# Will this change to a Trainium2 kernel pass its check?

The kernel runs 3 model parts in a row (whispe, codegen350, persimmon) on the 8 cores of one Trainium2 chip. It is written with Tile and Bass and kept as a source tree under src/, which a build step joins into one file. The check builds it, runs it in the instruction-level simulator with the race detector on, and compares the outputs with a reference. The source before the change passes.

## The change

~~~diff
--- a/src/codegen350/tables.py
+++ b/src/codegen350/tables.py
@@ -1,30 +1,28 @@
 from src.common.types import BF
 SEMS = ("tb_tp", "tb_ev", "tb_mm", "tb_out")
 def pe_turn(k):
-    k.pe.wait_ge(k.s["ln_ea"], 1)
-    k.pe.wait_ge(k.s["ln_eb"], 1)
     k.pe.wait_ge(k.s["c_ld2"], 16 * 5)
-    out = k.bank[2][:].bitcast(BF)
+    out = k.bank[6][:].bitcast(BF)
     for i, name in enumerate(("cos", "sin")):
         for m in range(4):
             at = 512 * i + 128 * m
             tp = k.pe.transpose(out[0:16, at:at + 128], k.t[name][:, m], k.t["ident"][:])
     tp.then_inc(k.s["tb_tp"], 1)
-def act_turned(k):
-    k.act.wait_ge(k.s["tb_tp"], 1)
-    k.act.wait_ge(k.s["c_pool"], 12)
-    src = k.bank[2][:].bitcast(BF)
-    for i, name in enumerate(("cosT", "sinT")):
-        out = k.t[name][0:16, :].rearrange("a (p m) -> a m p", m=4)
-        k.act.copy(out, src[0:16, 512 * i:512 * i + 512].rearrange("a (m p) -> a m p", m=4)).then_inc(k.s["tb_ev"], 1)
+def act_turned(k, i):
+    if i == 0:
+        k.act.wait_ge(k.s["tb_tp"], 1)
+        k.act.wait_ge(k.s["c_pool"], 12)
+    src = k.bank[6][0:16, 256 * i:256 * i + 256].bitcast(BF)
+    out = k.t[("cosT", "sinT")[i]][0:16, :].rearrange("a (p m) -> a m p", m=4)
+    k.act.copy(out, src.rearrange("a (m p) -> a m p", m=4)).then_inc(k.s["tb_ev"], 1)
 def pe_spread(k):
     spread = k.t["spread"][:].rearrange("p h x i e -> p (h x i e)")
     k.pe.wait_ge(k.s["c_pool"], 19)
     k.pe.wait_ge(k.s["tb_ev"], 2)
-    k.pe.matmul(k.bank[2][:], spread[0:17], k.t["cosT"][0:17, :], start=True, stop=True).then_inc(k.s["tb_mm"], 1)
-    k.pe.matmul(k.bank[3][:], spread[0:16], k.t["sinT"][0:16, :], start=True, stop=True).then_inc(k.s["tb_mm"], 1)
+    k.pe.matmul(k.bank[6][:], spread[0:17], k.t["cosT"][0:17, :], start=True, stop=True).then_inc(k.s["tb_mm"], 1)
+    k.pe.matmul(k.bank[7][:], spread[0:16], k.t["sinT"][0:16, :], start=True, stop=True).then_inc(k.s["tb_mm"], 1)
 def dve_tables(k):
     for i, name in enumerate(("ctab", "stab")):
         k.dve.wait_ge(k.s["tb_mm"], i + 1)
-        k.dve.tensor_copy(k.t[name][:], k.bank[2 + i][:]).then_inc(k.s["tb_out"], 1)
+        k.dve.tensor_copy(k.t[name][:], k.bank[6 + i][:]).then_inc(k.s["tb_out"], 1)
 
--- a/src/common/consts.py
+++ b/src/common/consts.py
@@ -2,7 +2,7 @@
 from src.common.types import ALU, AX
 NEG = -(2.0 ** 100)
 LOADED = (16 * 5, 16 * 10, 16 * 5)
-BANK = (6, 3, 0)
+BANK = (6, 4, 0)
 SEMS = ("c_pool", "c_ld0", "c_ld1", "c_ld2", "c_cols", "c_vec", "c_sel")
 IDENT, FILLED, SHAPED = 2, 12, 19
 def _row(k, queue, dst, name, sem):
--- a/src/main.py
+++ b/src/main.py
@@ -37,12 +37,12 @@
         with tc.tile_critical(name="first", done=done):
             first.emit(k, loads)
             done |= ends.first(k, places)
-        for g in (0, 1):
-            f1.store(k, g)
+        f1.store(k, 0)
         done = {}
         with tc.tile_critical(name="second", done=done):
             second.emit(k, loads)
             done |= ends.second(k)
+        f1.store(k, 1)
         for j in (0, 1):
             f2.store(k, j)
         done = {}
--- a/src/persimmon/plan.py
+++ b/src/persimmon/plan.py
@@ -3,7 +3,7 @@
 PLACES = {
     "own3": Place(B, (128, 8, 32), BF, "hand3", "mlp3"),
     "nall3": Place(B + KB, (128, 8, 8, 32), BF, "hand3", "mlp3"),
-    "hT3": Place(B + 5 * KB, (128, 16, 256), BF, "mlp3", "mlp3"),
+    "hT3": Place(A + 9 * KB, (128, 16, 256), BF, "hand3", "mlp3"),
     "rl0": Place(B + 13 * KB, (128, 256), F32, "mlp3", "mlp3"),
     "rl1": Place(B + 14 * KB, (128, 256), F32, "mlp3", "mlp3"),
     "hid3": Place(B + 15 * KB, (128, 8, 2, 128), BF, "mlp3", "mlp3"),
--- a/src/persimmon/up.py
+++ b/src/persimmon/up.py
@@ -1,6 +1,7 @@
 from src.common.plan import COL
 from src.common.types import ACT, ALU
 from src.persimmon.config import HIDDEN
+BANKS = (6, 7, 4, 5)
 SEMS = ("u3_gb", "u3_mm", "u3_rl", "u3_sq")
 REMOTE = ("r_e6a", "r_e6b")
 def dve_gain(k):
@@ -13,7 +14,13 @@
             out = k.t["hT3"][:, n].rearrange("p (m r i) -> p m r i", m=2, r=8)
             k.dve.tensor_scalar(out, src, vf[:, g + n:g + n + 1], vf[:, b + n:b + n + 1], ALU.mult, ALU.add).then_inc(k.s["u3_gb"], 1)
 def pe(k, tile):
-    out = k.bank[4 + tile % 4][:, 0:256]
+    out = k.bank[BANKS[tile % 4]][:, 0:256]
+    if tile == 0:
+        k.pe.wait_ge(k.s["y0_a"], 1)
+        k.pe.wait_ge(k.s["y0_b"], 1)
+    if tile == 2:
+        k.pe.wait_ge(k.s["y1_a"], 1)
+        k.pe.wait_ge(k.s["y1_b"], 1)
     if tile >= 4:
         k.pe.wait_ge(k.s["u3_sq"], tile - 3)
     for x in range(16):
@@ -27,10 +34,10 @@
     if tile >= 2:
         k.act.wait_ge(k.s["u3_sq"], tile - 1)
     k.act.wait_ge(k.s["u3_mm"], tile + 1)
-    k.act.activation(k.t[f"rl{tile % 2}"][:], k.bank[4 + tile % 4][:, 0:256], ACT.Relu, bias=k.t["vf"][:, b:b + 1]).then_inc(k.s["u3_rl"], 1)
+    k.act.activation(k.t[f"rl{tile % 2}"][:], k.bank[BANKS[tile % 4]][:, 0:256], ACT.Relu, bias=k.t["vf"][:, b:b + 1]).then_inc(k.s["u3_rl"], 1)
 def dve_square(k, tile):
     b = COL["persimmon_b_up"] + tile
     k.dve.wait_ge(k.s["u3_rl"], tile + 1)
     out = k.t["hid3"][:, tile].rearrange("p m t -> p (m t)")
-    k.dve.scalar_tensor_tensor(out, k.bank[4 + tile % 4][:, 0:256], k.t["vf"][:, b:b + 1], k.t[f"rl{tile % 2}"][:], ALU.add, ALU.mult).then_inc(k.s["u3_sq"], 1)
+    k.dve.scalar_tensor_tensor(out, k.bank[BANKS[tile % 4]][:, 0:256], k.t["vf"][:, b:b + 1], k.t[f"rl{tile % 2}"][:], ALU.add, ALU.mult).then_inc(k.s["u3_sq"], 1)
 
--- a/src/schedule/ends.py
+++ b/src/schedule/ends.py
@@ -1,6 +1,6 @@
 from src.common import arena
 SECOND = (
-    "hid2 wd2 wo2 mixT2 part0 part1 land20 land21 land22 land23 sel ones ident bd2 y0 y10 y11 half vf own3 nall3 hT3 hid3 "
+    "hid2 wd2 wo2 mixT2 part0 part1 land20 land21 land22 land23 sel ones ident bd2 y0 y10 y11 half vf x1h x1l land14 land15 bd1 own3 nall3 hT3 hid3 "
     "lm_st lm_mv lm_ve lm_rs lm_nb lm_n wu30 wu31 wu32 wu33 rl0 rl1 wd33"
 )
 THIRD = "hid3 wd30 wd31 wd32 wd33 part0 part1 part2 part3 land30 land31 land32 land33 ones bd3 ident y11 sel y20 y21 got20 got21"
@@ -13,20 +13,21 @@
     return {(k.s[f"p{i}"], v): [k.t[f"part{i}"][:]] for i, v in values.items()}
 def first(k, places):
     t = k.t
-    done = {(k.s["end1"], 4): _all(k, places, "start", "mlp2", but=("land20", "land21", "wd33")) + [k.d["y00"][:, :], k.d["y01"][:, :]]}
+    done = {(k.s["end1"], 4): _all(k, places, "start", "mlp2", but=("land20", "land21", "wd33", "y10", "y11", "hT3")) + [k.d["y00"][:, :]]}
     done |= {(k.s["w8"], 16): [t["wu30"][:]], (k.s["w9"], 16): [t["wu31"][:]], (k.s["w0"], 64): [t["wu32"][:]], (k.s["w1"], 32): [t["wu33"][:]]}
     done |= {(k.s["w2"], 32): [t["wd30"][:]], (k.s["w3"], 32): [t["wd31"][:]], (k.s["w4"], 32): [t["wd32"][:]], (k.s["w5"], 64): [t["wo2"][:]]}
     done |= _parts(k, {0: 32, 1: 32, 2: 32, 3: 32})
-    done |= {(k.s["sent"], 16 * 10): [t["y0"][:], t["own2"][:]]}
+    done |= {(k.s["sent"], 16 * 9): [t["y0"][:], t["own2"][:]]}
     done |= {(k.s["r_hello"], 16): [t["hello"][:]]}
-    done |= {(k.s["r_y00"], 16): [k.d["y00"][:, :]], (k.s["r_y01"], 16): [k.d["y01"][:, :]]}
+    done |= {(k.s["r_y00"], 16): [k.d["y00"][:, :]]}
     return done
 def second(k):
     t = k.t
-    done = {(k.s["end2"], 4): _listed(k, SECOND, range(8)) + [k.d["y10"][:, :], k.d["y11"][:, :]]}
+    done = {(k.s["end2"], 4): _listed(k, SECOND, range(8)) + [k.d[n][:, :] for n in ("y01", "y10", "y11")]}
     done |= {(k.s["w5"], 16): [t["wd33"][:]]}
     done |= _parts(k, {0: 16, 1: 16})
-    done |= {(k.s["sent"], 16 * 4): [t["y10"][:], t["y11"][:]]}
+    done |= {(k.s["sent"], 16 * 5): [t["y0"][:], t["y10"][:], t["y11"][:]]}
+    done |= {(k.s["r_y01"], 16): [k.d["y01"][:, :]]}
     done |= {(k.s["r_y10"], 16): [k.d["y10"][:, :]], (k.s["r_y11"], 16): [k.d["y11"][:, :]]}
     return done
 def third(k):
--- a/src/schedule/first.py
+++ b/src/schedule/first.py
@@ -50,8 +50,7 @@
     k.pool.wait_ge(k.s["r_e4b"], 16)
     for q in (4, 5):
         mlp.pool_part(k, q, f"e3{q}", f"land1{q}")
-    for g in (0, 1):
-        f1.pool_collect(k, g)
+    f1.pool_collect(k, 0)
     for q in (6, 7):
         mlp.pool_part(k, q, f"e5{m2.PIECES[q][0]}", f"land2{m2.PIECES[q][0]}")
 def dve(k):
@@ -72,8 +71,8 @@
     n1.lift(k, 5)
     consts.dve_sel(k)
     q1.dve_values(k, 1)
+    consts.dve_columns(k, 1)
     a1.dve(k)
-    consts.dve_columns(k, 1)
     u0, u1 = o1.NORM
     own.dve_stats(k, u0)
     own.dve_moments(k, u0)
@@ -86,11 +85,12 @@
     own.dve_lift(k, u1)
     o1.dve_low(k, 1)
     consts.dve_columns(k, 2)
-    tb.dve_tables(k)
     for g in (0, 1):
         mlp.dve_gain(k, m1.FFN[g])
     for q in range(4):
         mlp.dve_part(k, q, m1.BANKS[q][1])
+        if q == 2:
+            tb.dve_tables(k)
     q2.dve_pads(k)
     own.dve_stats(k, HAND2)
     own.dve_moments(k, HAND2)
@@ -102,7 +102,6 @@
     for n in (0, 1):
         q2.dve_products(k, n)
     q2.dve_values(k)
-    f1.dve_rows(k)
     a2.dve(k)
     for q in (6, 7):
         mlp.dve_part(k, q, m2.PIECES[q][1][1])
@@ -126,22 +125,24 @@
     own.act_keep(k, u1)
     own.act_scale(k, u1)
     own.act_lift(k, u1)
-    tb.act_turned(k)
     for tile in range(4):
         mlp.act_gelu(k, m1.FFN[0], tile)
     for q in range(4):
         mlp.act_part(k, q, m1.BANKS[q][0])
-    for tile in range(4):
+        if q < 2:
+            tb.act_turned(k, q)
+    for tile in (0, 1):
         mlp.act_gelu(k, m1.FFN[1], tile)
     own.act_keep(k, HAND2)
     own.act_scale(k, HAND2)
     own.act_lift(k, HAND2)
+    for tile in (2, 3):
+        mlp.act_gelu(k, m1.FFN[1], tile)
     for q in (4, 5):
         mlp.act_part(k, q, m1.BANKS[q][0])
+    q2.act_values(k)
     for n in (0, 1):
         q2.act_turned(k, n)
-    q2.act_values(k)
-    f1.act_rows(k)
     a2.act(k)
     for tile in range(4):
         mlp.act_gelu(k, m2.FFN, tile)
@@ -162,24 +163,25 @@
     n1.pe_turn(k, 5)
     q1.pe(k, 1)
     q1.pe_values(k, 1)
-    warm.pe(k, 6, 0)
+    k.pe.wait_ge(k.s["q1_vv"], 1)
+    consts.pe_columns(k, 1)
     a1.pe(k)
     k.pe.wait_ge(k.s["a1_mx"], 24)
-    consts.pe_columns(k, 1)
-    o1.pe(k, 0)
+    o1.pe_open(k, 0)
+    a1.pe_last(k, 4)
     o1.pe_open(k, 1)
+    a1.pe_last(k, 5)
+    for i in (0, 1):
+        o1.pe_half(k, 0, i)
     o1.pe_half(k, 1, 0)
-    k.pe.wait_ge(k.s["c_vec"], 3)
     own.pe_turn(k, o1.NORM[0])
     o1.pe_half(k, 1, 1)
+    k.pe.wait_ge(k.s["ln_lo"], 2)
+    consts.pe_columns(k, 2)
     k.pe.wait_ge(k.s["a1_mn"], 6)
     k.pe.wait_ge(k.s["a1_lf"], 6)
     own.pe_turn(k, o1.NORM[1])
-    tb.pe_turn(k)
-    k.pe.wait_ge(k.s["ln_lo"], 2)
-    consts.pe_columns(k, 2)
-    warm.pe(k, 4, 3)
-    tb.pe_spread(k)
+    warm.pe(k, 8, 3)
     big, small = m1.FFN
     k.pe.wait_ge(k.s["ln_lo"], 4)
     k.pe.wait_ge(k.s["ln_ea"], 2)
@@ -190,26 +192,33 @@
             mlp.pe_up(k, big, tile, half)
     k.pe.wait_ge(k.s["w4"], 16)
     k.pe.wait_ge(k.s["ge"], 4)
-    k.pe.wait_ge(k.s["tb_out"], 2)
     k.pe.wait_ge(k.s["c_vec"], 4)
     for q in range(4):
         if q >= 2:
             k.pe.wait_ge(k.s["da"], q - 1)
             k.pe.wait_ge(k.s["db"], q - 1)
         mlp.pe_down(k, big, q, m1.BANKS[q])
-    for tile in range(4):
+        if q == 0:
+            tb.pe_turn(k)
+        if q == 2:
+            tb.pe_spread(k)
+    k.pe.wait_ge(k.s["tb_out"], 2)
+    f1.pe_residual(k, 0)
+    for tile in (0, 1):
         mlp.pe_up(k, small, tile)
-    f1.pe_residual(k, 0)
     f1.pe_sum(k, 0)
+    for tile in (2, 3):
+        mlp.pe_up(k, small, tile)
     k.pe.wait_ge(k.s["da"], 4)
     k.pe.wait_ge(k.s["db"], 4)
+    own.pe_turn(k, HAND2)
     k.pe.wait_ge(k.s["ge"], 8)
     mlp.pe_down(k, small, 0, m1.BANKS[4])
-    own.pe_turn(k, HAND2)
+    warm.pe(k, 3, 4)
     k.pe.wait_ge(k.s["da"], 5)
     k.pe.wait_ge(k.s["db"], 5)
     mlp.pe_down(k, small, 1, m1.BANKS[5])
-    warm.pe(k, 10, 4)
+    warm.pe(k, 3, 4)
     k.pe.wait_ge(k.s["da"], 6)
     k.pe.wait_ge(k.s["db"], 6)
     k.pe.wait_ge(k.s["w5"], 64)
@@ -220,14 +229,10 @@
     for n in (0, 1):
         q2.pe_rotate(k, n)
     q2.pe_values(k)
+    mlp.pe_up(k, m2.FFN, 1)
+    a2.pe_first_scores(k)
     k.pe.wait_ge(k.s["ln_na"], 3)
     k.pe.wait_ge(k.s["ln_nc"], 3)
-    f1.pe_residual(k, 1)
-    f1.pe_sum(k, 1)
-    mlp.pe_up(k, m2.FFN, 1)
-    a2.pe_first_scores(k)
-    k.pe.wait_ge(k.s["y0_a"], 1)
-    k.pe.wait_ge(k.s["y0_b"], 1)
     mlp.pe_up(k, m2.FFN, 2)
     a2.pe_block(k, 0)
     mlp.pe_up(k, m2.FFN, 3)
--- a/src/schedule/second.py
+++ b/src/schedule/second.py
@@ -1,15 +1,17 @@
 from src.codegen350 import finish as f2
 from src.codegen350 import mlp as m2
-from src.common import mlp, stream
+from src.common import mlp, stream, warm
 from src.common import ownnorm as own
 from src.persimmon import up as u3
 from src.schedule.common import end
+from src.whispe import finish as f1
 def pool(k):
     for q in (8, 9):
         mlp.pool_part(k, q, f"e5{m2.PIECES[q][0]}", f"land2{m2.PIECES[q][0]}")
     own.pool_rstd(k, f2.HAND3)
     own.pool_gather_halves(k, f2.HAND3, "e6", "nall3")
     k.pool.wait_ge(k.s["r_e6b"], 16)
+    f1.pool_collect(k, 1)
     for j in (1, 0):
         f2.pool_collect(k, j)
 def dve(k):
@@ -19,8 +21,9 @@
     own.dve_moments(k, f2.HAND3)
     own.dve_scale(k, f2.HAND3)
     own.dve_lift(k, f2.HAND3)
+    f1.dve_rows(k)
+    f2.dve_rows(k)
     u3.dve_gain(k)
-    f2.dve_rows(k)
     for tile in range(8):
         u3.dve_square(k, tile)
 def act(k):
@@ -29,6 +32,7 @@
     own.act_keep(k, f2.HAND3)
     own.act_scale(k, f2.HAND3)
     own.act_lift(k, f2.HAND3)
+    f1.act_rows(k)
     f2.act_rows(k)
     for tile in range(8):
         u3.act_relu(k, tile)
@@ -37,13 +41,14 @@
         m2.pe_down(k, q)
     f2.pe_residual(k, 1)
     f2.pe_sum(k, 1)
-    own.pe_turn(k, f2.HAND3)
     k.pe.wait_ge(k.s["da"], 10)
     k.pe.wait_ge(k.s["db"], 10)
+    f1.pe_residual(k, 1)
+    f1.pe_sum(k, 1)
+    own.pe_turn(k, f2.HAND3)
     f2.pe_residual(k, 0)
     f2.pe_sum(k, 0)
-    k.pe.wait_ge(k.s["y1_a"], 1)
-    k.pe.wait_ge(k.s["y1_b"], 1)
+    warm.pe(k, 8, 1)
     for tile in range(8):
         u3.pe(k, tile)
 def emit(k, loads):
--- a/src/whispe/attention.py
+++ b/src/whispe/attention.py
@@ -1,4 +1,5 @@
 from src.common import softmax as sm
+from src.common import warm
 from src.whispe.config import Attn as C
 SEMS = sm.sems(C)
 def pe(k):
@@ -6,7 +7,10 @@
     k.pe.wait_ge(k.s["q1_vv"], 2)
     k.pe.wait_ge(k.s["q1_pad"], 5)
     sm.pe_scores(k, C, 0)
+    warm.pe(k, 8, 5)
     sm.pe_scores(k, C, 1)
+    warm.pe(k, 5, 5)
+    k.pe.wait_ge(k.s["c_vec"], 3)
     for b in (0, 1, 2):
         sm.pe_rows(k, C, b)
         if b < 2:
@@ -22,9 +26,9 @@
                 sm.pe_mix(k, C, 2 * b - 1)
         if b:
             sm.pe_turn(k, C, 2 * b - 1)
-    for n in (4, 5):
-        sm.pe_mix(k, C, n)
-        sm.pe_turn(k, C, n)
+def pe_last(k, n):
+    sm.pe_mix(k, C, n)
+    sm.pe_turn(k, C, n)
 def dve(k):
     for n in (0, 1, 2, 3):
         sm.dve_max(k, C, n)
--- a/src/whispe/plan.py
+++ b/src/whispe/plan.py
@@ -30,8 +30,8 @@
         "mixR10": Place(_b + 1536, (128, 8, 64), BF, "attn1", "out1"),
         "mixR11": Place(_b + 2560, (128, 8, 32), BF, "attn1", "out1"),
         "xo": Place(_b + 3 * KB, (96, 1024), BF, "start", "out1"),
-        "x1h": Place(_b + 5 * KB, (96, 1024), BF, "out1", "hand2"),
-        "x1l": Place(_b + 7 * KB, (96, 1024), BF, "out1", "hand2"),
+        "x1h": Place(_b + 5 * KB, (96, 1024), BF, "out1", "hand3"),
+        "x1l": Place(_b + 7 * KB, (96, 1024), BF, "out1", "hand3"),
         "ln_n": Place(_b + 9 * KB, (96, 1024), BF, "out1", "hand2"),
         "own10": Place(_b + 11 * KB, (128, 8, 64), BF, "out1", "mlp1"),
         "own11": Place(_b + 12 * KB, (128, 8, 32), BF, "out1", "mlp1"),
@@ -45,6 +45,6 @@
         "ln_rs": Place(_b + 31 * KB + 128, (96, 8), F32, "out1", "hand2"),
         "ln_nb": Place(_b + 31 * KB + 160, (96, 8), F32, "out1", "hand2"),
     }
-    | {f"land1{q}": Place(_b + 32 * KB + 2 * KB * q, (128, 1024), BF, "mlp1", "hand2") for q in range(6)}
+    | {f"land1{q}": Place(_b + 32 * KB + 2 * KB * q, (128, 1024), BF, "mlp1", "hand2" if q < 4 else "hand3") for q in range(6)}
 )
 
~~~

## Review

The change moves PSUM banks, arena places and the order of the engines. Which files does src/ hold, so that the places, semaphores and orders can be followed?

~~~text
$ wc -l src/*
     1 src/NAME
   112 src/bringup/base.py
    98 src/bringup/l1.py
   115 src/bringup/l2.py
    63 src/bringup/l3.py
   206 src/build.py
    30 src/codegen350/attention.py
    31 src/codegen350/config.py
    34 src/codegen350/finish.py
    13 src/codegen350/mlp.py
    29 src/codegen350/plan.py
    53 src/codegen350/qkv.py
    29 src/codegen350/tables.py
    40 src/common/arena.py
    64 src/common/consts.py
     9 src/common/ctx.py
    12 src/common/exchange.py
    66 src/common/mlp.py
    76 src/common/ownnorm.py
    40 src/common/plan.py
     9 src/common/sems.py
   106 src/common/softmax.py
    25 src/common/stream.py
     7 src/common/types.py
     4 src/common/warm.py
    53 src/main.py
    13 src/persimmon/config.py
    22 src/persimmon/down.py
    30 src/persimmon/finish.py
    14 src/persimmon/plan.py
    35 src/persimmon/up.py
    24 src/schedule/common.py
    38 src/schedule/ends.py
   248 src/schedule/first.py
    55 src/schedule/second.py
    31 src/schedule/third.py
    46 src/whispe/attention.py
    35 src/whispe/config.py
    41 src/whispe/finish.py
    28 src/whispe/fold.py
     9 src/whispe/mlp.py
    63 src/whispe/norm_in.py
    45 src/whispe/outproj.py
    49 src/whispe/plan.py
    45 src/whispe/qkv.py
  2196 total
~~~

The change swaps the bank of the step 1 column turns from 3 to 4. Which semaphores do the column functions of src/common/consts.py wait on and raise?

~~~text
$ cat -n src/common/consts.py | sed -n '1,64p'
1	from src.common.plan import STEP, VECTORS
2	from src.common.types import ALU, AX
3	NEG = -(2.0 ** 100)
4	LOADED = (16 * 5, 16 * 10, 16 * 5)
5	BANK = (6, 3, 0)
6	SEMS = ("c_pool", "c_ld0", "c_ld1", "c_ld2", "c_cols", "c_vec", "c_sel")
7	IDENT, FILLED, SHAPED = 2, 12, 19
8	def _row(k, queue, dst, name, sem):
9	    queue.dma_start(dst, k.ins[name].rearrange("(o n) -> o n", o=1)).then_inc(k.s[sem], 16)
10	def _vectors(k, queue, step):
11	    for name, parts, cols, first in VECTORS[step]:
12	        at = first - STEP[step]
13	        _row(k, queue, k.t[f"vrow{step}"][:, 128 * at:128 * (at + parts * cols)], name, f"c_ld{step}")
14	def act_early(k):
15	    _vectors(k, k.act, 0)
16	    _row(k, k.act, k.t["bv"][:], "whispe_b_v", "c_ld0")
17	def sp_late(k):
18	    _vectors(k, k.sp, 1)
19	    for dst, name in (("bo", "whispe_b_o"), ("bd1", "whispe_b_down"), ("bd2", "codegen350_b_down"), ("bd3", "persimmon_b_down")):
20	        _row(k, k.sp, k.t[dst][:], name, "c_ld1")
21	    _vectors(k, k.sp, 2)
22	def sp_angles(k):
23	    for name in ("cos", "sin"):
24	        k.sp.dma_start(k.t[name][:], k.ins["codegen350_" + name].rearrange("(p m) d -> p m d", p=128)).then_inc(k.s["c_ld2"], 16)
25	def pe_columns(k, step):
26	    k.pe.wait_ge(k.s[f"c_ld{step}"], LOADED[step])
27	    for name, parts, cols, first in VECTORS[step]:
28	        for x in range(parts * cols):
29	            h, j, at = x // cols, x % cols, first - STEP[step]
30	            row = k.t[f"vrow{step}"][:, 128 * (at + h * cols):128 * (at + h * cols + cols)]
31	            mm = k.pe.matmul(k.bank[BANK[step]][:, at + x:at + x + 1], row[:, j::cols], k.t["ones"][0:1, 0:1], start=True, stop=True)
32	    mm.then_inc(k.s["c_cols"], 1)
33	def dve_columns(k, step):
34	    bank = k.bank[BANK[step]]
35	    k.dve.wait_ge(k.s["c_cols"], step + 1)
36	    k.dve.tensor_copy(k.t["vf"][:, STEP[step]:STEP[step + 1]], bank[:, 0:STEP[step + 1] - STEP[step]]).then_inc(k.s["c_vec"], 1)
37	    if step == 0:
38	        k.dve.tensor_copy(k.t["vb"][:], bank[:, 8:16]).then_inc(k.s["c_vec"], 1)
39	def pool_ident(k):
40	    s = k.s["c_pool"]
41	    k.pool.memset(k.t["ident"][:], 1.0).then_inc(s, 1)
42	    k.pool.wait_ge(s, 1)
43	    k.pool.affine_select(k.t["ident"][:], k.t["ident"][:], [[-1, 128]], ALU.is_equal, 0.0, base=0, channel_multiplier=1).then_inc(s, 1)
44	def pool_fill(k):
45	    t, s = k.t, k.s["c_pool"]
46	    for name, value in (("half", -0.5), ("ones", 1.0), ("sel", 0.0), ("seltmp", 1.0), ("mask", 0.0), ("maskT", 0.0), ("spread", 1.0)):
47	        k.pool.memset(t[name][:], value).then_inc(s, 1)
48	    k.pool.memset(t["swap"][:, :, 0], -1.0).then_inc(s, 1)
49	    k.pool.memset(t["swap"][:, :, 1], 1.0).then_inc(s, 1)
50	    k.pool.memset(t["cosT"][:], 1.0).then_inc(s, 1)
51	def pool_shape(k):
52	    t, s = k.t, k.s["c_pool"]
53	    k.pool.wait_ge(s, FILLED)
54	    k.pool.affine_select(t["seltmp"][:], t["seltmp"][:], [[1, 16], [16, 8]], ALU.is_equal, 0.0, base=0, channel_multiplier=-1).then_inc(s, 1)
55	    for name, sign in (("mask", 1), ("maskT", -1)):
56	        k.pool.affine_select(t[name][:], t[name][:], [[-sign, 128]], ALU.is_ge, NEG, base=0, channel_multiplier=sign).then_inc(s, 1)
57	    for e in (0, 1):
58	        k.pool.affine_select(t["swap"][:, :, e], t["swap"][:, :, e], [[-2, 64]], ALU.is_equal, 0.0, base=e - 1, channel_multiplier=1).then_inc(s, 1)
59	    k.pool.affine_select(t["spread"][:, :, 0], t["spread"][:, :, 0], [[0, 2], [-1, 16], [0, 2]], ALU.is_equal, 0.0, base=0, channel_multiplier=1).then_inc(s, 1)
60	    k.pool.affine_select(t["spread"][:, :, 1], t["spread"][:, :, 1], [[0, 2], [0, 16], [0, 2]], ALU.is_equal, 0.0, base=-16, channel_multiplier=1).then_inc(s, 1)
61	def dve_sel(k):
62	    k.dve.wait_ge(k.s["c_pool"], FILLED + 1)
63	    with k.nc.allow_low_precision("sums of one 1 and zeros"):
64	        k.dve.tensor_reduce(k.t["sel"][:, 80:96], k.t["seltmp"][:], AX.X, ALU.add).then_inc(k.s["c_sel"], 1)
~~~

Which banks do the scores, logits and mixes of the whispe attention use, as set in its configuration?

~~~text
$ cat -n src/whispe/config.py | sed -n '1,35p'
1	T, BLOCKS = 768, 3
2	TILES = 6
3	GROUPS = ((0, 4), (4, 6))
4	ON_DVE = (0, 5)
5	LIFT_DVE = (1, 3, 5)
6	OWN = (64, 32)
7	ROWS = ((0, 64), (64, 96))
8	_ALL = slice(None)
9	_QKV = tuple(("wqkv1", (_ALL, i), f"whispe_w_{n}", "(p k) n -> p k n", dict(p=128), (), (128, 3, 8, 128)) for i, n in enumerate("qkv"))
10	_WO = tuple((f"wo1{h}", _ALL, "whispe_w_o", "(r p) n -> p r n", dict(p=128), (_ALL, slice(4 * h, 4 * h + 4)), (128, 4, 1024)) for h in (0, 1))
11	LOADS = (
12	    (_QKV, "start", "qkv1"),
13	    (_WO[:1], "start", "out1"),
14	    (_WO[1:], "start", "out1"),
15	    ((("wu1", _ALL, "whispe_w_up", "(p k) n -> p k n", dict(p=128), (), (128, 8, 512)),), "start", "hand2"),
16	    ((("wd1", _ALL, "whispe_w_down", "(p f) n -> p f n", dict(p=128), (), (128, 4, 1024)),), "start", "hand2"),
17	)
18	class Attn:
19	    p, layer, causal = "a1", "1", False
20	    tiles = (0, 1, 2, 3, 4, 5)
21	    blocks = (0, 1, 2)
22	    parts = 2
23	    sbanks, lbanks, mbank, tbank = (0, 1, 2, 3), (4, 5), 6, 7
24	    pieces = (((0, 0, 512), (1, 0, 512), (0, 512, 768), (1, 512, 768)),) * 6
25	    runs = tuple((h, tuple((kt, 256 * kt, 0, 256, False) for kt in (2 * a, 2 * a + 1))) for h in (0, 1) for a in (0, 1, 2))
26	    runs = (runs,) * 3
27	    keys = ((0, 1, 2, 3, 4, 5),) * 6
28	    @staticmethod
29	    def column(n, kt):
30	        return 256 * kt + 128 * (n % 2)
31	    @staticmethod
32	    def lifted(k, n):
33	        j, u = n // 2, n % 2
34	        g, at = (0, 32 * j) if j < 2 else (1, 0)
35	        return k.t[f"mixT1{g}"][:, 4 * u:4 * u + 4, at:at + 32], "p (c i) -> p c i", dict(c=4)
~~~

src/whispe/config.py gives banks 0 to 3 for scores, 4 and 5 for logits, 6 for mixes, 7 for turns. Hazards: (a) column writes in bank 4; (b) table work in 6, 7; (c) hT3 moved, x1h, x1l kept longer; (d) f1 rows in second. The change moves calls of own.pe_turn. Which banks, waits and increments do the functions of src/common/ownnorm.py hold?

~~~text
$ cat -n src/common/ownnorm.py | sed -n '1,76p'
1	from typing import NamedTuple
2	from src.common.exchange import gather
3	from src.common.types import ACT, ALU, BF, EPS
4	SEMS = ("ln_x", "ln_st", "ln_ag", "ln_ve", "ln_pw", "ln_hi", "ln_nb", "ln_na", "ln_nc", "ln_tp", "ln_ea", "ln_eb", "ln_lo")
5	class Own(NamedTuple):
6	    u: int
7	    rows: tuple
8	    x: tuple
9	    turned: tuple
10	    keep: str
11	    own: str
12	    scratch: str
13	    @property
14	    def r(self):
15	        return slice(*self.rows)
16	def dve_stats(k, o):
17	    st = k.t[o.scratch + "_st"]
18	    k.dve.wait_ge(k.s["ln_x"], 2 * o.u + 1)
19	    k.dve.bn_stats(st[o.r, 0:6], k.bank[o.x[0]][o.r, :])
20	    k.dve.wait_ge(k.s["ln_x"], 2 * o.u + 2)
21	    k.dve.bn_stats(st[o.r, 6:12], k.bank[o.x[1]][o.r, :]).then_inc(k.s["ln_st"], 1)
22	def dve_moments(k, o):
23	    mv, ve = k.t[o.scratch + "_mv"], k.t[o.scratch + "_ve"]
24	    k.dve.wait_ge(k.s["ln_st"], o.u + 1)
25	    k.dve.bn_aggr(mv[o.r], k.t[o.scratch + "_st"][o.r]).then_inc(k.s["ln_ag"], 1)
26	    k.dve.wait_ge(k.s["ln_ag"], o.u + 1)
27	    k.dve.tensor_scalar_add(ve[o.r, 0:1], mv[o.r, 1:2], EPS).then_inc(k.s["ln_ve"], 1)
28	def pool_rstd(k, o):
29	    k.pool.wait_ge(k.s["ln_ve"], o.u + 1)
30	    rs, ve = k.t[o.scratch + "_rs"], k.t[o.scratch + "_ve"]
31	    k.pool.tensor_tensor(rs[o.r, 0:1], ve[o.r, 0:1], k.t["half"][o.r, 0:1], ALU.pow).then_inc(k.s["ln_pw"], 1)
32	def act_keep(k, o):
33	    k.act.wait_ge(k.s["ln_st"], o.u + 1)
34	    for i in (0, 1):
35	        k.act.copy(k.t[o.keep][o.r, 512 * i:512 * i + 512], k.bank[o.x[i]][o.r, :]).then_inc(k.s["ln_hi"], 1)
36	def dve_scale(k, o):
37	    mv, rs, nb = (k.t[o.scratch + x] for x in ("_mv", "_rs", "_nb"))
38	    k.dve.wait_ge(k.s["ln_pw"], o.u + 1)
39	    k.dve.tensor_scalar(nb[o.r, 0:1], mv[o.r, 0:1], rs[o.r, 0:1], -1.0, ALU.mult, ALU.mult).then_inc(k.s["ln_nb"], 1)
40	    k.dve.wait_ge(k.s["ln_hi"], 2 * o.u + 1)
41	    k.dve.tensor_scalar(k.t[o.scratch + "_n"][o.r, 0:512], k.bank[o.x[0]][o.r, :], mv[o.r, 0:1], rs[o.r, 0:1], ALU.subtract, ALU.mult).then_inc(k.s["ln_na"], 1)
42	def act_scale(k, o):
43	    if o.u:
44	        k.act.wait_ge(k.s["ln_tp"], 2 * o.u)
45	    k.act.wait_ge(k.s["ln_nb"], o.u + 1)
46	    rs, nb = k.t[o.scratch + "_rs"], k.t[o.scratch + "_nb"]
47	    k.act.activation(k.t[o.scratch + "_n"][o.r, 512:1024], k.bank[o.x[1]][o.r, :], ACT.Identity, bias=nb[o.r, 0:1], scale=rs[o.r, 0:1]).then_inc(k.s["ln_nc"], 1)
48	def pe_turn(k, o):
49	    k.pe.wait_ge(k.s["ln_na"], o.u + 1)
50	    k.pe.wait_ge(k.s["ln_nc"], o.u + 1)
51	    n, ng = k.t[o.scratch + "_n"], o.rows[1] - o.rows[0]
52	    for c in range(8):
53	        out = k.bank[o.turned[c // 4]][:].bitcast(BF)[:, ng * (c % 4):ng * (c % 4) + ng]
54	        tp = k.pe.transpose(out, n[o.r, c::8], k.t["ident"][o.r, o.r])
55	        if c % 4 == 3:
56	            tp.then_inc(k.s["ln_tp"], 1)
57	def act_lift(k, o):
58	    ng = o.rows[1] - o.rows[0]
59	    k.act.wait_ge(k.s["ln_tp"], 2 * o.u + 1)
60	    src = k.bank[o.turned[0]][:].bitcast(BF)[:, 0:4 * ng].rearrange("p (c t) -> p c t", c=4)
61	    k.act.copy(k.t[o.own][:, 0:4], src).then_inc(k.s["ln_ea"], 1)
62	def dve_lift(k, o):
63	    ng = o.rows[1] - o.rows[0]
64	    k.dve.wait_ge(k.s["ln_tp"], 2 * o.u + 2)
65	    src = k.bank[o.turned[1]][:].bitcast(BF)[:, 0:4 * ng].rearrange("p (c t) -> p c t", c=4)
66	    k.dve.tensor_copy(k.t[o.own][:, 4:8], src).then_inc(k.s["ln_eb"], 1)
67	def pool_gather(k, o, name, hall):
68	    k.pool.wait_ge(k.s["ln_ea"], o.u + 1)
69	    k.pool.wait_ge(k.s["ln_eb"], o.u + 1)
70	    gather(k, name, k.t[hall][:].rearrange("p r c t -> p r (c t)"), k.t[o.own][:].rearrange("p c t -> p (c t)"))
71	def pool_gather_halves(k, o, name, hall):
72	    n = 4 * (o.rows[1] - o.rows[0])
73	    dst, src = k.t[hall][:].rearrange("p r c t -> p r (c t)"), k.t[o.own][:].rearrange("p c t -> p (c t)")
74	    for half, lifted in enumerate(("ln_ea", "ln_eb")):
75	        k.pool.wait_ge(k.s[lifted], o.u + 1)
76	        gather(k, name + "ab"[half], dst[:, :, n * half:n * half + n], src[:, n * half:n * half + n])
~~~

Also open: which banks and counts do the up and down products and the parts of src/common/mlp.py use?

~~~text
$ cat -n src/common/mlp.py | sed -n '1,66p'
1	from typing import NamedTuple
2	from src.common.exchange import deal_rows
3	from src.common.types import ACT, ALU
4	SEMS = ("mg", "up", "ge", "dn", "da", "db")
5	class Ffn(NamedTuple):
6	    u: int
7	    tokens: int
8	    hall: str
9	    arrival: tuple
10	    gain: int
11	    bias: int
12	    wu: str
13	    b_up: int
14	    ubanks: tuple
15	    hid: str
16	    wd: str
17	def dve_gain(k, f):
18	    hall, vf = k.t[f.hall], k.t["vf"]
19	    k.dve.wait_ge(k.s["c_vec"], 3)
20	    for c in range(8):
21	        if c % 4 == 0:
22	            k.dve.wait_ge(k.s["r_" + f.arrival[c // 4]], 16)
23	        part = hall[:, :, c, :]
24	        g, b = vf[:, f.gain + c:f.gain + c + 1], vf[:, f.bias + c:f.bias + c + 1]
25	        k.dve.tensor_scalar(part, part, g, b, ALU.mult, ALU.add).then_inc(k.s["mg"], 1)
26	def pe_up(k, f, tile, half=None):
27	    bank, col = f.ubanks[tile]
28	    out = k.bank[bank][:, col:col + 8 * f.tokens].rearrange("p (r t) -> p r t", r=8)
29	    for c in range(8) if half is None else range(4 * half, 4 * half + 4):
30	        if tile == 0:
31	            k.pe.wait_ge(k.s["mg"], 8 * f.u + c + 1)
32	        mm = k.pe.matmul(out, k.t[f.wu][:, c, tile::4], k.t[f.hall][:, :, c, :], start=c == 0, stop=c == 7)
33	    if half != 0:
34	        mm.then_inc(k.s["up"], 1)
35	def act_gelu(k, f, tile):
36	    bank, col = f.ubanks[tile]
37	    k.act.wait_ge(k.s["c_vec"], 3)
38	    last = max(i for i in range(4) if f.ubanks[i][0] == bank)
39	    k.act.wait_ge(k.s["up"], 4 * f.u + last + 1)
40	    n = f.tokens // 16
41	    src = k.bank[bank][:, col:col + 8 * f.tokens].rearrange("p (r m i) -> p r m i", r=8, m=n)
42	    dst = k.t[f.hid][:, tile].rearrange("p m (r i) -> p r m i", r=8)
43	    k.act.activation(dst, src, ACT.Gelu_apprx_tanh, bias=k.t["vf"][:, f.b_up + tile:f.b_up + tile + 1]).then_inc(k.s["ge"], 1)
44	def pe_down(k, f, m, banks, extra=None):
45	    hid, wd = k.t[f.hid], k.t[f.wd]
46	    for half in (0, 1):
47	        cols, out = slice(512 * half, 512 * half + 512), k.bank[banks[half]][:]
48	        for i in range(4):
49	            mm = k.pe.matmul(out, hid[:, i, m], wd[:, i, cols], start=i == 0, stop=i == 3 and extra is None)
50	        if extra is not None:
51	            mm = k.pe.matmul(out, extra[0], extra[1][:, cols], start=False, stop=True)
52	        mm.then_inc(k.s["dn"], 1)
53	def act_part(k, q, bank):
54	    k.act.wait_ge(k.s["dn"], 2 * q + 1)
55	    if 4 <= q < 8:
56	        k.act.wait_ge(k.s[f"p{q % 4}"], 16)
57	    k.act.copy(k.t[f"part{q % 4}"][:, 0:512], k.bank[bank][:]).then_inc(k.s["da"], 1)
58	def dve_part(k, q, bank):
59	    k.dve.wait_ge(k.s["dn"], 2 * q + 2)
60	    if 4 <= q < 8:
61	        k.dve.wait_ge(k.s[f"p{q % 4}"], 16)
62	    k.dve.tensor_copy(k.t[f"part{q % 4}"][:, 512:1024], k.bank[bank][:]).then_inc(k.s["db"], 1)
63	def pool_part(k, q, name, land):
64	    k.pool.wait_ge(k.s["da"], q + 1)
65	    k.pool.wait_ge(k.s["db"], q + 1)
66	    deal_rows(k, name, k.t[land][:], k.t[f"part{q % 4}"][:], f"p{q % 4}")
~~~

f1.pe_residual, pe_sum, dve_rows, act_rows, pool_collect and store are moved across the two blocks. Which tiles, banks, semaphores and queues does src/whispe/finish.py use?

~~~text
$ cat -n src/whispe/finish.py | sed -n '1,41p'
1	from src.common.exchange import collect
2	from src.whispe.config import OWN, ROWS
3	SEMS = ("y0_x", "y0_a", "y0_b")
4	REMOTE = ("r_y00", "r_y01")
5	def pe_residual(k, g):
6	    r = slice(*ROWS[g])
7	    for i in (0, 1):
8	        out, cols = k.bank[6 + i][r, :], slice(512 * i, 512 * i + 512)
9	        k.pe.matmul(out, k.t["ones"][0:1, 0:OWN[g]], k.t["bd1"][:, cols], start=True, stop=False)
10	        for x in ("x1h", "x1l"):
11	            k.pe.matmul(out, k.t["ident"][0:r.stop, r], k.t[x][0:r.stop, cols], start=False, stop=False)
12	def pe_sum(k, g):
13	    r, n, first = slice(*ROWS[g]), OWN[g] // 16, 4 * g
14	    for m in range(n):
15	        k.pe.wait_ge(k.s[f"r_e3{first + m}"], 16)
16	        for i in (0, 1):
17	            sel = k.t["sel"][:, 80 - 16 * m:80 - 16 * m + OWN[g]]
18	            mm = k.pe.matmul(k.bank[6 + i][r, :], sel, k.t[f"land1{first + m}"][:, 512 * i:512 * i + 512], start=False, stop=m == n - 1)
19	            if m == n - 1:
20	                mm.then_inc(k.s["y0_x" if g else "ln_x"], 1)
21	def act_rows(k):
22	    r = slice(*ROWS[1])
23	    k.act.wait_ge(k.s["y0_x"], 1)
24	    k.act.copy(k.t["y0"][r, 0:512], k.bank[6][r, :]).then_inc(k.s["y0_a"], 1)
25	def dve_rows(k):
26	    r = slice(*ROWS[1])
27	    k.dve.wait_ge(k.s["y0_x"], 2)
28	    k.dve.tensor_copy(k.t["y0"][r, 512:1024], k.bank[7][r, :]).then_inc(k.s["y0_b"], 1)
29	def pool_collect(k, g):
30	    if g == 0:
31	        k.pool.wait_ge(k.s["ln_hi"], 6)
32	    else:
33	        k.pool.wait_ge(k.s["y0_a"], 1)
34	        k.pool.wait_ge(k.s["y0_b"], 1)
35	    collect(k, f"y0{g}", k.d[f"y0{g}"][:, :], k.t["y0"][slice(*ROWS[g]), :])
36	def store(k, g):
37	    j0, n = 2 * g, 2 - g
38	    out = k.outs[0].rearrange("(j c i) d -> j c i d", j=3, c=8)
39	    src = k.d[f"y0{g}"][:, :].rearrange("(c j i) d -> j c i d", c=8, j=n)
40	    for j in range(n):
41	        k.sp.dma_start(out[j0 + j], src[j])
~~~

Still open: the banks of the first feed-forward block. Which lines of src/whispe/mlp.py set FFN and BANKS?

~~~text
$ grep -rnE 'Place\(|BANKS|FFN|Ffn\(|k\.bank\[|^    [0-9(]|wait_ge|then_inc' src/whispe/mlp.py
5:FFN = (
6:    Ffn(0, 64, "hall10", ("e20a", "e20b"), *_VEC, ((4, 0), (5, 0), (6, 0), (7, 0)), "hid10", "wd1"),
7:    Ffn(1, 32, "hall11", ("e21", "e21"), *_VEC, ((4, 0), (4, 256), (5, 0), (5, 256)), "hid11", "wd1"),
9:BANKS = ((0, 1), (2, 3), (0, 1), (2, 3), (0, 1), (0, 1))
~~~

The places decide hazard (c). What does src/whispe/plan.py give for offsets and last phases?

~~~text
$ cat -n src/whispe/plan.py | sed -n '1,49p'
1	from src.common.arena import A, B, Place
2	from src.common.types import BF, F32, KB
3	_a, _b = A, B
4	PLACES = (
5	    {f"x{m}": Place(_a + 2 * KB * m, (128, 1024), BF, "start", "norm1") for m in range(6)}
6	    | {f"n{m}": Place(_a + 12 * KB + 2 * KB * m, (128, 1024), BF, "start", "norm1") for m in range(3)}
7	    | {"hT": Place(_a + 18 * KB, (128, 8, 768), BF, "norm1", "qkv1")}
8	    | {f"{n}1{h}": Place(_a + 30 * KB + 1536 * i, (128, 768), BF, "start", "attn1")
9	       for i, (n, h) in enumerate((n, h) for n in "qk" for h in (0, 1))}
10	    | {
11	        "v1": Place(_a + 36 * KB, (128, 6, 2, 66), BF, "start", "attn1"),
12	        "pT10": Place(_a + 38 * KB, (128, 2, 1536), BF, "attn1", "attn1"),
13	        "pT11": Place(_a + 44 * KB, (128, 2, 1536), BF, "attn1", "attn1"),
14	        "mix1": Place(_a + 50 * KB, (128, 2, 128), BF, "attn1", "attn1"),
15	        "n1_st": Place(_a + 51 * KB, (128, 6, 12), F32, "start", "norm1"),
16	        "n1_mv": Place(_a + 51 * KB + 288, (128, 6, 2), F32, "start", "norm1"),
17	        "n1_ve": Place(_a + 51 * KB + 352, (128, 8), F32, "start", "norm1"),
18	        "n1_rs": Place(_a + 51 * KB + 384, (128, 8), F32, "start", "norm1"),
19	        "n1_nb": Place(_a + 51 * KB + 576, (128, 8), F32, "start", "norm1"),
20	        "qb1": Place(_a + 51 * KB + 608, (128, 2), F32, "start", "qkv1"),
21	        "vb1": Place(_a + 51 * KB + 640, (1, 128), BF, "start", "qkv1"),
22	        "wf1": Place(_b + 13 * KB, (128, 3, 8, 128), BF, "start", "qkv1"),
23	        "a1_mx": Place(_a + 51 * KB + 416, (128, 6, 2, 2), F32, "attn1", "attn1"),
24	        "a1_nm": Place(_a + 51 * KB + 512, (128, 6, 2), BF, "attn1", "attn1"),
25	        "a1_rc": Place(_a + 51 * KB + 544, (128, 6, 2), F32, "attn1", "attn1"),
26	    }
27	    | {
28	        "mixT10": Place(_b, (128, 8, 64), BF, "attn1", "out1"),
29	        "mixT11": Place(_b + 1024, (128, 8, 32), BF, "attn1", "out1"),
30	        "mixR10": Place(_b + 1536, (128, 8, 64), BF, "attn1", "out1"),
31	        "mixR11": Place(_b + 2560, (128, 8, 32), BF, "attn1", "out1"),
32	        "xo": Place(_b + 3 * KB, (96, 1024), BF, "start", "out1"),
33	        "x1h": Place(_b + 5 * KB, (96, 1024), BF, "out1", "hand2"),
34	        "x1l": Place(_b + 7 * KB, (96, 1024), BF, "out1", "hand2"),
35	        "ln_n": Place(_b + 9 * KB, (96, 1024), BF, "out1", "hand2"),
36	        "own10": Place(_b + 11 * KB, (128, 8, 64), BF, "out1", "mlp1"),
37	        "own11": Place(_b + 12 * KB, (128, 8, 32), BF, "out1", "mlp1"),
38	        "hall10": Place(_b + 13 * KB, (128, 8, 8, 64), BF, "out1", "mlp1"),
39	        "hall11": Place(_b + 21 * KB, (128, 8, 8, 32), BF, "out1", "hand2"),
40	        "hid10": Place(_b + 25 * KB, (128, 4, 4, 128), BF, "mlp1", "mlp1"),
41	        "hid11": Place(_b + 29 * KB, (128, 4, 2, 128), BF, "mlp1", "hand2"),
42	        "ln_st": Place(_b + 31 * KB, (96, 12), F32, "out1", "hand2"),
43	        "ln_mv": Place(_b + 31 * KB + 64, (96, 2), F32, "out1", "hand2"),
44	        "ln_ve": Place(_b + 31 * KB + 96, (96, 8), F32, "out1", "hand2"),
45	        "ln_rs": Place(_b + 31 * KB + 128, (96, 8), F32, "out1", "hand2"),
46	        "ln_nb": Place(_b + 31 * KB + 160, (96, 8), F32, "out1", "hand2"),
47	    }
48	    | {f"land1{q}": Place(_b + 32 * KB + 2 * KB * q, (128, 1024), BF, "mlp1", "hand2") for q in range(6)}
49	)
~~~

The column turns of step 1 now come before a1.pe and write bank 4. Which banks and waits does src/whispe/qkv.py hold around q1_vv?

~~~text
$ cat -n src/whispe/qkv.py | sed -n '1,45p'
1	from src.common.types import ACT
2	from src.whispe.config import GROUPS
3	SEMS = ("q1_mm", "q1_ev", "q1_vv", "q1_pad")
4	def dve_pads(k):
5	    for h in (0, 1):
6	        pad = slice(64 - 64 * h, 128 - 64 * h)
7	        k.dve.memset(k.t[f"q1{h}"][pad], 0.0).then_inc(k.s["q1_pad"], 1)
8	        k.dve.memset(k.t[f"k1{h}"][pad], 1.0).then_inc(k.s["q1_pad"], 1)
9	    k.dve.memset(k.t["v1"][:, :, :, 64:65], 1.0).then_inc(k.s["q1_pad"], 1)
10	def pe(k, g):
11	    a, b = GROUPS[g]
12	    k.pe.wait_ge(k.s["n1_la"], (2, 3)[g])
13	    k.pe.wait_ge(k.s["n1_ld"], (2, 3)[g])
14	    for i in (0, 1):
15	        for c in range(8):
16	            if g == 0 and i == 0:
17	                k.pe.wait_ge(k.s["q1_wf"], c + 1)
18	            out = k.bank[2 + 3 * g + i][:, 0:128 * (b - a)]
19	            mm = k.pe.matmul(out, k.t["wf1"][:, i, c], k.t["hT"][:, c, 128 * a:128 * b], start=c == 0, stop=c == 7)
20	        mm.then_inc(k.s["q1_mm"], 1)
21	def pe_values(k, g):
22	    a, b = GROUPS[g]
23	    if g == 0:
24	        k.pe.wait_ge(k.s["q1_fb"], 3)
25	    for m in range(a, b):
26	        out = k.bank[4 + 3 * g][:, 128 * (m - a):128 * (m - a) + 128]
27	        k.pe.matmul(out, k.t["ones"][0:1, :], k.t["vb1"][:], start=True, stop=False)
28	        for c in range(8):
29	            mm = k.pe.matmul(out, k.t["hT"][:, c, 128 * m:128 * m + 128], k.t["wf1"][:, 2, c], start=False, stop=c == 7)
30	    mm.then_inc(k.s["q1_mm"], 1)
31	def act_evacuate(k, g):
32	    a, b = GROUPS[g]
33	    if g == 0:
34	        k.act.wait_ge(k.s["q1_fb"], 3)
35	    for i, n in enumerate("qk"):
36	        k.act.wait_ge(k.s["q1_mm"], 3 * g + i + 1)
37	        bank = k.bank[2 + 3 * g + i]
38	        for h in (0, 1):
39	            r = slice(64 * h, 64 * h + 64)
40	            k.act.activation(k.t[f"{n}1{h}"][r, 128 * a:128 * b], bank[r, 0:128 * (b - a)], ACT.Identity, bias=k.t["qb1"][r, i:i + 1]).then_inc(k.s["q1_ev"], 1)
41	def dve_values(k, g):
42	    a, b = GROUPS[g]
43	    k.dve.wait_ge(k.s["q1_mm"], 3 * g + 3)
44	    src = k.bank[4 + 3 * g][:, 0:128 * (b - a)].rearrange("p (t h e) -> p t h e", t=b - a, h=2)
45	    k.dve.tensor_copy(k.t["v1"][:, a:b, :, 0:64], src).then_inc(k.s["q1_vv"], 1)
~~~

Hazard (b) and the turn of HAND2 depend on its banks. Which lines of src define HAND2, the places of persimmon, and its loads?

~~~text
$ grep -rnE 'HAND2 =|^    +\(+[0-9], [0-9]+\)|COL\[.*\(\(|^(A|B|_C|RING|END|ORDER|PHASES|ARENA|SIZE)\b|^A, B|Own\([0-9]|Place\((B|A) .*(mlp3|hand3)|"mlp3"|hand3.*end|ON_DVE|wu3|wd3|land3|part\{' src
src/bringup/l3.py:41:    land = k.big.tile([128, 2, 2048], BF, name="land3")
src/common/arena.py:5:STAGES = ("start", "norm1", "qkv1", "attn1", "out1", "mlp1", "hand2", "qkv2", "attn2", "mlp2", "hand3", "mlp3", "end")
src/common/mlp.py:57:    k.act.copy(k.t[f"part{q % 4}"][:, 0:512], k.bank[bank][:]).then_inc(k.s["da"], 1)
src/common/mlp.py:62:    k.dve.tensor_copy(k.t[f"part{q % 4}"][:, 512:1024], k.bank[bank][:]).then_inc(k.s["db"], 1)
src/common/mlp.py:66:    deal_rows(k, name, k.t[land][:], k.t[f"part{q % 4}"][:], f"p{q % 4}")
src/common/plan.py:3:_C = CONST
src/common/plan.py:32:} | {f"part{i}": Place(RING + 2 * KB * i, (128, 1024), BF, "mlp1", "end") for i in range(4)}
src/common/sems.py:1:RING = tuple(f"w{i}" for i in range(10))
src/whispe/config.py:4:ON_DVE = (0, 5)
src/whispe/norm_in.py:2:from src.whispe.config import LIFT_DVE, ON_DVE
src/whispe/norm_in.py:4:ACT_TILES = tuple(m for m in range(6) if m not in ON_DVE)
src/whispe/norm_in.py:24:    if m not in ON_DVE:
src/whispe/norm_in.py:45:    if m in ON_DVE:
src/whispe/norm_in.py:46:        k.pe.wait_ge(k.s["n1_sd"], ON_DVE.index(m) + 1)
src/persimmon/down.py:15:            mm = k.pe.matmul(k.bank[banks[half]][:], k.t["hid3"][:, f, m], k.t[f"wd3{f // 2}"][:, f % 2, at:at + 512], start=f == 0, stop=f == 7)
src/persimmon/down.py:22:    mlp.pool_part(k, q, f"e7{q - 10}", f"land3{q - 10}")
src/persimmon/config.py:2:_UP = tuple((f"wu3{n}", slice(None), "persimmon_w_up", "(s p k) n -> s p k n", dict(s=2, p=128), (n // 2, slice(None), slice(4 * (n % 2), 4 * (n % 2) + 4)), (128, 4, 1024)) for n in range(4))
src/persimmon/config.py:3:_DOWN = tuple((f"wd3{n}", slice(None), "persimmon_w_down", "(p f) n -> p f n", dict(p=128), (slice(None), slice(2 * n, 2 * n + 2)), (128, 2, 2048)) for n in range(4))
src/persimmon/config.py:5:    (_UP[0:1], "start", "mlp3", (("mg", 8),)),
src/persimmon/config.py:6:    (_UP[1:2], "start", "mlp3", (("mg", 8),)),
src/persimmon/config.py:7:    (_UP[2:3], "attn1", "mlp3", (("q1_wf", 8), ("q1_fb", 3), ("mg", 8))),
src/persimmon/config.py:8:    (_UP[3:4], "mlp1", "mlp3", (("ln_x", 4), ("q2_mm", 3))),
src/persimmon/config.py:9:    (_DOWN[0:1], "mlp1", "mlp3", (("ln_x", 4), ("q2_mm", 3))),
src/persimmon/config.py:10:    (_DOWN[1:2], "qkv2", "mlp3", (("up", 8),)),
src/persimmon/config.py:11:    (_DOWN[2:3], "qkv2", "mlp3", (("dn", 12),)),
src/persimmon/config.py:12:    (_DOWN[3:4], "hand3", "mlp3", (("dn", 20), ("u3_gb", 1))),
src/persimmon/plan.py:4:    "own3": Place(B, (128, 8, 32), BF, "hand3", "mlp3"),
src/persimmon/plan.py:5:    "nall3": Place(B + KB, (128, 8, 8, 32), BF, "hand3", "mlp3"),
src/persimmon/plan.py:6:    "hT3": Place(B + 5 * KB, (128, 16, 256), BF, "mlp3", "mlp3"),
src/persimmon/plan.py:7:    "rl0": Place(B + 13 * KB, (128, 256), F32, "mlp3", "mlp3"),
src/persimmon/plan.py:8:    "rl1": Place(B + 14 * KB, (128, 256), F32, "mlp3", "mlp3"),
src/persimmon/plan.py:9:    "hid3": Place(B + 15 * KB, (128, 8, 2, 128), BF, "mlp3", "mlp3"),
src/persimmon/plan.py:10:    "y20": Place(B + 27 * KB, (64, 512), BF, "mlp3", "end"),
src/persimmon/plan.py:11:    "y21": Place(B + 36 * KB, (64, 512), BF, "mlp3", "end"),
src/persimmon/plan.py:12:    "got20": Place(B + 28 * KB, (64, 8, 512), BF, "mlp3", "end"),
src/persimmon/plan.py:13:    "got21": Place(A + KB, (64, 8, 512), BF, "hand3", "end"),
src/persimmon/plan.py:14:} | {f"land3{q}": Place(B + 19 * KB + 2 * KB * q, (128, 1024), BF, "mlp3", "mlp3") for q in range(4)}
src/persimmon/up.py:23:        mm = k.pe.matmul(out, k.t[f"wu3{n // 4}"][:, n % 4, tile::HIDDEN], k.t["hT3"][:, n], start=x == 0, stop=x == 15)
src/persimmon/finish.py:18:            mm = k.pe.matmul(k.bank[BANK][32 * n:32 * n + 32, :], sel, k.t[f"land3{x}"][:, 512 * half:512 * half + 512], start=False, stop=m == 1)
src/schedule/common.py:21:HAND2 = ownnorm.Own(2, (0, 64), (6, 7), (2, 3), "y0", "own2", "ln")
(57 lines in all)
~~~

The printed lines place HAND2 in banks 6, 7 with turns in 2, 3. Hazard (d) needs the residual of the codegen block, as it may read the y0 rows that f1.dve_rows and f1.act_rows now write later. Which rows does src/codegen350/finish.py read, and which semaphores do its copies raise?

~~~text
$ cat -n src/codegen350/finish.py | sed -n '1,34p'
1	from src.common.exchange import collect
2	from src.common.ownnorm import Own
3	SEMS = ("y1_x", "y1_a", "y1_b")
4	REMOTE = ("r_y10", "r_y11")
5	HAND3 = Own(3, (0, 32), (0, 1), (2, 3), "y11", "own3", "lm")
6	BANKS = ((4, 5), (0, 1))
7	def pe_residual(k, j):
8	    for i in (0, 1):
9	        out, cols = k.bank[BANKS[j][i]][0:32, :], slice(512 * i, 512 * i + 512)
10	        k.pe.matmul(out, k.t["ones"][0:1, 0:32], k.t["bd2"][:, cols], start=True, stop=False)
11	        k.pe.matmul(out, k.t["ident"][0:64, 32 * j:32 * j + 32], k.t["y0"][0:64, cols], start=False, stop=False)
12	def pe_sum(k, j):
13	    for u in (0, 1):
14	        k.pe.wait_ge(k.s[f"r_e5{2 * j + u}"], 16)
15	        for i in (0, 1):
16	            sel = k.t["sel"][:, 80 - 16 * u:112 - 16 * u]
17	            mm = k.pe.matmul(k.bank[BANKS[j][i]][0:32, :], sel, k.t[f"land2{2 * j + u}"][:, 512 * i:512 * i + 512], start=False, stop=u == 1)
18	            if u:
19	                mm.then_inc(k.s["ln_x" if j else "y1_x"], 1)
20	def act_rows(k):
21	    k.act.wait_ge(k.s["y1_x"], 1)
22	    k.act.copy(k.t["y10"][:, 0:512], k.bank[BANKS[0][0]][0:32, :]).then_inc(k.s["y1_a"], 1)
23	def dve_rows(k):
24	    k.dve.wait_ge(k.s["y1_x"], 2)
25	    k.dve.tensor_copy(k.t["y10"][:, 512:1024], k.bank[BANKS[0][1]][0:32, :]).then_inc(k.s["y1_b"], 1)
26	def pool_collect(k, j):
27	    if j:
28	        k.pool.wait_ge(k.s["ln_hi"], 8)
29	    else:
30	        k.pool.wait_ge(k.s["y1_a"], 1)
31	        k.pool.wait_ge(k.s["y1_b"], 1)
32	    collect(k, f"y1{j}", k.d[f"y1{j}"][:, :], k.t[f"y1{j}"][:])
33	def store(k, j):
34	    k.sp.dma_start(k.outs[1][256 * j:256 * j + 256, :], k.d[f"y1{j}"][:, :])
~~~

The residual reads y0 rows 0 to 63. One thing is open: which banks does FFN of src/codegen350/mlp.py give tile 1, now filled ahead of the waits on ln_na and ln_nc, and tiles 2 and 3?

~~~text
$ cat -n src/codegen350/mlp.py | sed -n '1,13p'
1	from src.common import mlp
2	from src.common.mlp import Ffn
3	from src.common.plan import COL
4	REMOTE = tuple(f"r_e5{m}" for m in range(4))
5	FFN = Ffn(2, 64, "hall2", ("e4a", "e4b"), COL["codegen350_g_a"], COL["codegen350_b_a"], "wu2", COL["codegen350_b_up"],
6	          ((4, 0), (5, 0), (6, 0), (7, 0)), "hid2", "wd2")
7	PIECES = {6: (2, (4, 5)), 7: (3, (6, 7)), 8: (0, (4, 5)), 9: (1, (6, 7))}
8	def pe_down(k, q):
9	    m, banks = PIECES[q]
10	    if q >= 8:
11	        k.pe.wait_ge(k.s["da"], q - 1)
12	        k.pe.wait_ge(k.s["db"], q - 1)
13	    mlp.pe_down(k, FFN, m, banks, extra=(k.t["mixT2"][:, m], k.t["wo2"]))
~~~

src/codegen350/mlp.py line 6 gives tiles 0 to 3 banks 4 to 7, so tile 1 in bank 5 does not touch banks 6 and 7, and tiles 2 and 3 follow the waits on ln_na and ln_nc. Among the points still unread are the bitcast of a sliced bank and the slot of wd33. Does the changed kernel pass the check?

## Verdict

1. The change moves the step 1 column turns and the tables to other banks, changes the warm products, reorders engines, and moves f1's second group into the second block.
2. Bank 4 columns: q1_vv at 1 covers the reader of bank 4 (qkv.py 41-45); c_vec at 3 precedes pe_rows.
3. Tables in 6, 7: ge at 4 frees them, tb_ev at 2 precedes the spread, tb_out at 2 precedes f1.pe_residual.
4. HAND2 turns use banks 2, 3, free at da 4, db 4; small gelu uses 4, 5, so turning ahead of ge 8 is safe. Its lift precedes gelu 2, 3: no cycle.
5. Places: x1h, x1l at B+5 to B+9 KB are free once hT3 lies at A+9 to A+17 KB, beyond got21.
6. Second block: da 10, db 10 guard banks 6, 7; y0 and y1 waits guard up banks 6, 7, 4, 5; bank 1 warm follows ln_na, ln_nc of HAND3.
7. One collect moves: sent 9 and 5.
8. Heaviest risk, bank reuse, is closed. Open: the sliced bitcast and wd33's slot, likely harmless.

Forecast: passes.

## The check

~~~text
tile_stack_whispe_codegen350_persimmon.py: 39 modules, 1662 lines
Relative error of output 0 in the simulator: 3.503e-03
Relative error of output 1 in the simulator: 4.930e-03
Relative error of output 2 in the simulator: 5.715e-03
1 passed
~~~

## What the pass rests on

The check passed, with relative errors up to 5.715e-03. The safety of moving the tables into banks 6 and 7 rests likely most on the wait for tb_out at 2, ahead of f1.pe_residual. Which exceptions does the library define for its race detector?

~~~text
$ grep -rnE 'RaceCondition|race.detect|vector.clock|happens.before' lib/concourse
(library or docs, not printed)
~~~

The grep pointed to lib/concourse/race_detector.pyi, whose lines 41 to 54 define exceptions, with a separate one for conflicts in a PSUM bank. Does the kernel still pass once the tensor engine starts f1.pe_residual without waiting for tb_out at 2?

The wait for tb_out at 2 holds the tensor engine until dve_tables has copied banks 6 and 7 into ctab and stab. The change makes f1.pe_residual(0) the next writer of these banks. Without the wait, the highest counts of da and db that PE has waited for by then are 2, raised by parts 0 and 1, and the vector queue runs dve_tables after part 2. Nothing then orders the vector engine's reads of banks 6 and 7 with the residual's writes, so the race detector should report the pair, even if the copies happen to end first.

~~~diff
--- a/src/schedule/first.py
+++ b/src/schedule/first.py
@@ -202,7 +202,6 @@
             tb.pe_turn(k)
         if q == 2:
             tb.pe_spread(k)
-    k.pe.wait_ge(k.s["tb_out"], 2)
     f1.pe_residual(k, 0)
     for tile in (0, 1):
         mlp.pe_up(k, small, tile)
~~~

Data race: the race detector should raise RaceCondition, or its PSUM bank variant, on bank6 or bank7, between the tensor_copy of src/codegen350/tables.py dve_tables and the matmul of f1.pe_residual.

~~~text
tile_stack_whispe_codegen350_persimmon.py: 39 modules, 1661 lines
E   concourse.bass_interp.WorkerRaceCondition: Worker process crashed during simulation: 1 (exit code 1), 2 (exit code 1), 3 (exit code 1), 4 (exit code 1), 5 (exit code 1), 6 (exit code 1), 8 (exit code 1)
E   Worker 1 raised bass_rust.PsumBankConflict: PSUM bank conflict (core 0): PE WRITE(bank6) and the earlier DVE READ(bank6) both use PSUM bank 6, partitions 0-31, and nothing orders them: the earlier instruction is DVE instruction #123 and engine PE is only synchronized with DVE instructions through #121. Two engines may not access one 2048-byte PSUM bank within the same 32-partition quadrant at the same time, reads included and whether or not their bytes overlap (here partitions 0-127 on DVE and 0-63 on PE): the bank is one single-ported RAM per partition and the hardware does not arbitrate. On trn2 the NEFF runs to completion and NRT reports TRAINIUM_NC_ERROR_TYPE_PSUM_COLLISION (NRT_EXEC_COMPLETED_WITH_ERR, code 1004), a colliding read can return corrupted data and a colliding Activation or DVE write is mostly dropped; measured for every pairing of a PE write, an Activation read or write and a DVE read or write in one block, clean across quadrants and across banks. Order the two with a semaphore wait, or put them on different banks. (neuron-cc's scheduler fences such pairs, in a 
E   Prior Instruction I-845 : DVE TensorCopy wait:S[tb_mm]>=1 out=[dt.bfloat16@timed_kernel/ctab_118_set:[[512, 128], [1, 512]]] in=[dt.float32@bank6_set:[[512, 128], [1, 512]]]  update:S[tb_out]++1 layer=timed_kernel
E   Current Instruction I-1628 :  PE Matmult out=[dt.float32@bank6_set:[[512, 64], [1, 512]]] in=[dt.bfloat16@timed_kernel/bd1_113_set:[[1024, 1], [1, 512]], dt.bfloat16@timed_kernel/ones_95_set:[[128, 1], [1, 64]]] start_tensor_calc=True stop_tensor_calc=False tile_size=(32, 64) tile_position=(0, 0)  layer=timed_kernel
E   Prior READ AP: PhysicalAccessPattern(ap=[[512, 128], [1, 512]], offset=0, dtype=dt.float32, dynamic_ap_info=None, memref='bank6', memsetref='bank6_set', shape_register=None, bass_ap=None)
E   Current WRITE AP: PhysicalAccessPattern(ap=[[512, 64], [1, 512]], offset=0, dtype=dt.float32, dynamic_ap_info=None, memref='bank6', memsetref='bank6_set', shape_register=None, bass_ap=None)
E   Prior Instruction Traceback:
E     File "test_sim_stack_whispe_codegen350_persimmon.py", line 1161, in test_tile_stack_whispe_codegen350_persimmon
E       _rtest()
E     File "test_sim_stack_whispe_codegen350_persimmon.py", line 867, in test_tile_stack_whispe_codegen350_persimmon
E       _ret = tile_stack_whispe_codegen350_persimmon_kernel(tc, ins, outs)
E     File "src/main.py:38, in tile_stack_whispe_codegen350_persimmon_kernel
E       schedule_first__emit(k, loads)
E     File "src/schedule/first.py:250, in schedule_first__emit
E       schedule_first__dve(k)
E     File "src/schedule/first.py:93, in schedule_first__dve
E       codegen350_tables__dve_tables(k)
E     File "src/codegen350/tables.py:27, in codegen350_tables__dve_tables
E       k.dve.tensor_copy(k.t[name][:], k.bank[6 + i][:]).then_inc(k.s["tb_out"], 1)
E   Current Instruction Traceback:
E     File "test_sim_stack_whispe_codegen350_persimmon.py", line 1161, in test_tile_stack_whispe_codegen350_persimmon
E       _rtest()
E     File "test_sim_stack_whispe_codegen350_persimmon.py", line 867, in test_tile_stack_whispe_codegen350_persimmon
E       _ret = tile_stack_whispe_codegen350_persimmon_kernel(tc, ins, outs)
E     File "src/main.py:38, in tile_stack_whispe_codegen350_persimmon_kernel
E       schedule_first__emit(k, loads)
E     File "src/schedule/first.py:251, in schedule_first__emit
E       schedule_first__pe(k)
E     File "src/schedule/first.py:205, in schedule_first__pe
E       whispe_finish__pe_residual(k, 0)
E     File "src/whispe/finish.py:9, in whispe_finish__pe_residual
E       k.pe.matmul(out, k.t["ones"][0:1, 0:whispe_config__OWN[g]], k.t["bd1"][:, cols], start=True, stop=False)
E   (The other workers' errors are in this exception's `raised`, and on stderr.)
1 failed
~~~

## Why

In the changed kernel, `pe_spread` in `src/codegen350/tables.py` writes banks 6 and 7, and `dve_tables` copies them into `ctab` and `stab`, raising `tb_out` twice. In `src/schedule/first.py` the tensor engine waits for `tb_out` at 2 before `f1.pe_residual(k, 0)` writes partitions 0 to 63 of both banks. The changed kernel passed. With that wait alone removed, worker 1 raised `PsumBankConflict` on `bank6`, between the `ctab` copy and the residual's matmul. The runs isolate this wait only; the other parts of the change passed together and were not tested singly.

In the source before the change and in the version that passed, the tensor engine's next write to the table banks after `pe_spread` came behind a wait for `tb_out` at 2; without that wait, the changed kernel failed.

Read before the verdict: src/common/consts.py:1-64, src/whispe/config.py:1-35, src/common/ownnorm.py:1-76, src/common/mlp.py:1-66, src/whispe/finish.py:1-41, src/whispe/plan.py:1-49, src/whispe/qkv.py:1-45, src/codegen350/finish.py:1-34, src/codegen350/mlp.py:1-13.
